# Will this change to a Trainium2 kernel pass its check?

The kernel runs 3 model parts in a row (gemma, jetmoe, whisper) on the 8 cores of one Trainium2 chip. It is written with Tile and Bass and kept as a source tree under src/, which a build step joins into one file. The check builds it, runs it in the instruction-level simulator with the race detector on, and compares the outputs with a reference. The source before the change passes.

## The change

~~~diff
--- a/src/gemma/finish.py
+++ b/src/gemma/finish.py
@@ -5,13 +5,10 @@
 from src.gemma.config import D
 NEXT_D, NEXT_EPS = 2048, 1e-5
 LEAD = 2
-PIECES = [(0, 0, SPLIT), (1, 0, SPLIT)]
+PIECES = [(0, 640), (640, SPLIT)]
 def open_gather(kit):
-    every, at = [], 0
-    for k, (_, lo, hi) in enumerate(PIECES):
-        n = hi - lo + (LEAD if k == 0 else 0)
-        every.append(kit.arena.tile("x3_all", [P, 4, n], BF16, at=at))
-        at += -(-n * 8 // 32) * 32
+    first = LEAD + PIECES[0][1]
+    every = [kit.arena.tile("x3_all", [P, 8, n], BF16, at=at) for n, at in ((first, 0), (SPLIT - PIECES[0][1], 16 * first))]
     kit.exchange.open(every)
     kit.keep(x3_all=every)
 def finish(kit):
@@ -31,14 +28,14 @@
     total = norms.pair_sum(nc, arena, kit.consts, 4, small[:, 5:6])
     norms.rstd(nc, kit.consts, small[:, 6:7], total[:], NEXT_D, NEXT_EPS)
     norms.split_float(nc, x3[:, 0:1], x3[:, 1:2], small[:, 6:7])
-    for k, (h, lo, hi) in enumerate(PIECES):
-        lead = LEAD if k == 0 else 0
-        send = x3[64 * h : 64 * h + 64, LEAD + lo - lead : LEAD + hi]
-        kit.exchange.gather(kit["x3_all"][k][:], send, "R (j p) f -> S (R p) j f", {"j": 4})
+    for k, (lo, hi) in enumerate(PIECES):
+        send = x3[:, LEAD + lo - (LEAD if k == 0 else 0) : LEAD + hi]
+        kit.exchange.gather(kit["x3_all"][k][:], send, "R (k p) f -> S (R p) k f", {"k": 8})
     kit.keep(x3=rows)
 def store(kit):
     out = kit.outs[0].rearrange("(j p) d -> p j d", p=P)
-    for (h, lo, hi), piece in zip(PIECES, kit["x3_all"]):
-        first = h * SPLIT + lo
-        kit.nc.sync.dma_start(out=out[:, :, first : first + hi - lo], in_=piece[:, :, lo - hi :])
+    for (lo, hi), piece in zip(PIECES, kit["x3_all"]):
+        for h in range(2):
+            first = h * SPLIT + lo
+            kit.nc.sync.dma_start(out=out[:, :, first : first + hi - lo], in_=piece[:, 4 * h : 4 * h + 4, lo - hi :])
 
--- a/src/jetmoe/combine.py
+++ b/src/jetmoe/combine.py
@@ -16,8 +16,13 @@
         for i, lo, width in parts_of(D, h):
             cols = slice(h * SPLIT + lo, h * SPLIT + lo + width)
             ps = kit.arena.bank(banks[(3 * h + i) % len(banks)], [P, width])
-            group(nc, ps[:], [(lhsT, rhs[:, cols]) for lhsT, rhs in pairs])
-            nc.vector.tensor_tensor(send[:, lo : lo + width], ps[:], extra[:, max(0, j - 1), cols], op=ALU.add)
+            products, more = [(lhsT, rhs[:, cols]) for lhsT, rhs in pairs], extra[:, max(0, j - 1), cols]
+            if j == 0:
+                group(nc, ps[:], products)
+                nc.vector.tensor_tensor(send[:, lo : lo + width], ps[:], more, op=ALU.add)
+            else:
+                group(nc, ps[:], [*products, (kit.consts.ident[:], more)])
+                nc.scalar.copy(out=send[:, lo : lo + width], in_=ps[:])
             if i == 2:
                 self.sums.send(j, h, send)
             yield
@@ -29,7 +34,7 @@
     def tail(self):
         for j in range(1, BLOCKS):
             for h in range(2):
-                yield from self.piece(j, h, (4, 5))
+                yield from self.piece(j, h, (5, 6))
         self.kit.stream.free("j_sd", "j_extra1")
     def fold(self, blocks, banks):
         return self.sums.fold([(j, h) for j in blocks for h in range(2)], banks)
--- a/src/jetmoe/finish.py
+++ b/src/jetmoe/finish.py
@@ -16,6 +16,7 @@
     for i, acc in enumerate(sums):
         cols = slice(i * STEP, (i + 1) * STEP)
         kit.nc.vector.tensor_tensor(x4[:, cols], acc[:], x4[:, cols], op=ALU.add)
+    gather_all(kit)
 def gather_all(kit):
     x4, every = kit["x4"], kit["x4_all"]
     for half in range(2):
--- a/src/jetmoe/gather.py
+++ b/src/jetmoe/gather.py
@@ -13,16 +13,19 @@
         self.hTe = self.kit.arena.tile("j_hTe", [P, DC, SLOTS], BF16)
         self.evac = Evacuate(self.kit.nc, "va")
         self.kit.keep(j_hTe=self.hTe)
-    def normalize(self, k, half, lo, hi):
-        nc, piece = self.kit.nc, self.kit["x3_all"][k]
+    def normalize(self, k, lo, hi):
+        nc, piece, blocks = self.kit.nc, self.kit["x3_all"][k], []
+        lead = piece.shape[2] - (hi - lo)
         if k == 0:
-            nc.vector.tensor_tensor(self.scale[:], piece[:, :, 0], piece[:, :, 1], op=ALU.add)
-        first, lead = half * SPLIT + lo, piece.shape[2] - (hi - lo)
-        n = min(hi - lo, D - first)
-        for j in range(4):
-            out, rows = self.h[:, j, first : first + n], piece[:, j, lead : lead + n]
-            nc.vector.tensor_scalar(out, rows, self.scale[:, j : j + 1], None, op0=ALU.mult)
-        return range(first // P, (first + n) // P)
+            nc.vector.tensor_tensor(self.scale[:], piece[:, :4, 0], piece[:, :4, 1], op=ALU.add)
+        for half in range(2):
+            first = half * SPLIT + lo
+            n = min(hi - lo, D - first)
+            for j in range(4):
+                out, rows = self.h[:, j, first : first + n], piece[:, 4 * half + j, lead : lead + n]
+                nc.vector.tensor_scalar(out, rows, self.scale[:, j : j + 1], None, op0=ALU.mult)
+            blocks += range(first // P, (first + n) // P)
+        return blocks
     def gather(self, c):
         kit, nc = self.kit, self.kit.nc
         ps = kit.arena.bank(c % 4, [P, SLOTS])
--- a/src/schedule.py
+++ b/src/schedule.py
@@ -100,9 +100,7 @@
     return combine
 def whisper(kit, combine):
     self_attn.attend(kit)
-    moe_finish.tail(kit, combine.fold([1, 2, 3], (5, 6, 7)))
     whisper_setup.open_cross(kit)
-    moe_finish.gather_all(kit)
-    cross_attn.attend(kit)
+    cross_attn.attend(kit, lambda: moe_finish.tail(kit, combine.fold([1, 2, 3], (5, 6, 7))))
     whisper_mlp.run(kit)
 
--- a/src/whisper/cross_attn.py
+++ b/src/whisper/cross_attn.py
@@ -3,12 +3,13 @@
 from src.whisper import rows
 from src.whisper.config import DC, E, HC, HEADS, N, SCALE, head
 MAX_AT, LOW_AT, ROW = HC + HEADS, HC + 2 * HEADS, HC + 3 * HEADS
-def attend(kit):
+def attend(kit, before_scores):
     nc, arena, stream = kit.nc, kit.arena, kit.stream
     hT = rows.normed_turned(kit, kit["w_x5"][:], "w_g_c", "w_b_c")
     kit.keep(w_xc=rows.plus_bias(kit, "w_xc", kit["w_x5"][:], "w_b_co"))
     qT = queries(kit, stream.take("w_cq"), hT)
     stream.free("w_cq")
+    before_scores()
     om = arena.tile("w_om", [N, ROW], BF16)
     high = om[:, MAX_AT : MAX_AT + HEADS]
     maxima(kit, qT, high)
--- a/src/whisper/rows.py
+++ b/src/whisper/rows.py
@@ -11,17 +11,19 @@
     return turned(kit, "w_hT", hn[:], kit[bias], kit[gain])
 def turned(kit, name, rows, bias, gain=None):
     nc, arena = kit.nc, kit.arena
-    flipped = arena.bank(0, [P, DC, N], BF16)
     columns = rows.rearrange("t (p c) -> t c p", c=DC)
-    for c in range(DC):
-        nc.tensor.transpose(flipped[:, c, :], columns[:, c, :], kit.consts.ident[:N, :N])
     out = arena.tile(name, [P, DC, N], BF16)
-    evac = Evacuate(nc, "va")
-    for c in range(DC):
-        if gain is None:
-            evac.shifted(out[:, c, :], flipped[:, c, :], bias[:, c : c + 1])
-        else:
-            evac.affine(out[:, c, :], flipped[:, c, :], gain[:, c : c + 1], bias[:, c : c + 1])
+    for engine, bank, first, last in (("a", 4, 0, 4), ("v", 0, 4, DC)):
+        flipped = arena.bank(bank, [P, last - first, N], BF16)
+        for c in range(first, last):
+            nc.tensor.transpose(flipped[:, c - first, :], columns[:, c, :], kit.consts.ident[:N, :N])
+        evac = Evacuate(nc, engine)
+        for c in range(first, last):
+            args = out[:, c, :], flipped[:, c - first, :]
+            if gain is None:
+                evac.shifted(*args, bias[:, c : c + 1])
+            else:
+                evac.affine(*args, gain[:, c : c + 1], bias[:, c : c + 1])
     return out
 def full_width(kit, pairs, first_bank):
     out = []
--- a/src/whisper/self_attn.py
+++ b/src/whisper/self_attn.py
@@ -5,9 +5,8 @@
 def project(kit):
     nc, arena, stream = kit.nc, kit.arena, kit.stream
     x = kit["w_x"][:N, :]
-    hT = rows.normed_turned(kit, x, "w_g_a", "w_b_a", fill=4)
+    hT = rows.normed_turned(kit, x, "w_g_a", "w_b_a", fill=2)
     kit.stream.resume(kit["w_stats_read"])
-    kit.keep(w_xa=rows.plus_bias(kit, "w_xa", x, "w_b_o"))
     qT = rows.heads(kit, "w_qT", stream.take("w_q"), hT, kit["w_b_q"], 1)
     kT = rows.heads(kit, "w_kT", stream.take("w_k"), hT, kit["w_b_k"], 2)
     v = arena.tile("w_v", [N, HC], BF16)
@@ -41,7 +40,7 @@
     nc, arena = kit.nc, kit.arena
     qT, kT, v = project(kit)
     p = softmax(kit, qT, kT)
-    kit.fill(5)
+    kit.fill(4)
     flipped = arena.bank(3, [P, HEADS, N], BF16)
     for i in range(HEADS):
         nc.tensor.transpose(flipped[:N, i, :], p[:, i, :], kit.consts.ident[:N, :N])
@@ -58,6 +57,7 @@
         Evacuate(nc, "v").shifted(send[:n, m, :], mix[:n, m, :], kit["w_b_v"][:n, m : m + 1])
     every, y_all = kit["w_mixT_all"], kit["w_y_all"]
     kit.exchange.gather(every[:], send[:].rearrange("p m t -> p (m t)"), "R p f -> S p R f")
+    kit.keep(w_xa=rows.plus_bias(kit, "w_xa", kit["w_x"][:N, :], "w_b_o"))
     kit.fill(6)
     mixT = every[:].rearrange("p r (m t) -> p r m t", m=3)
     w = kit.stream.take("w_o")
~~~

## Review

The diff moves moe_finish.tail and gather_all from whisper() in src/schedule.py into cross_attn.attend, and changes the fill counts 4, 5 to 2, 4. Which steps surround whisper() in src/schedule.py, and how is kit.fill fed?

~~~text
$ cat -n src/schedule.py | sed -n '1,80p'
1	from src.common import consts
2	from src.common.arena import Arena
3	from src.common.consts import Consts
4	from src.common.exchange import Exchange
5	from src.common.kit import Kit
6	from src.common.stream import RING_BYTES, Stream
7	from src.common.types import AF, BF16, P
8	from src.common.vectors import Vectors
9	from src.gemma import finish, mlp, plan, post, qkv, setup
10	from src.gemma.attention import Attention
11	from src.jetmoe import experts, overflow, routing
12	from src.jetmoe import finish as moe_finish
13	from src.jetmoe import plan as moe_plan
14	from src.jetmoe.combine import Combine
15	from src.jetmoe.gather import Rows
16	from src.jetmoe.shared import Shared
17	from src.whisper import cross_attn, memory, self_attn
18	from src.whisper import mlp as whisper_mlp
19	from src.whisper import plan as whisper_plan
20	from src.whisper import setup as whisper_setup
21	STAGES = ["setup", *plan.STAGES, *moe_plan.STAGES, *whisper_plan.STAGES, "end"]
22	HANDOVER = [
23	    ("x3", (2 + 1152) * 2, "g_out", "j_out"),
24	    ("x3_all", 18496, "g_down", "j_shared"),
25	    ("x4_all", 4 * 2048 * 2, "w_cross", "w_cross"),
26	]
27	def all_buffers():
28	    return consts.BUFFERS + plan.BUFFERS + moe_plan.BUFFERS + whisper_plan.BUFFERS + HANDOVER
29	def all_loads(ins, extra):
30	    whisper = whisper_plan.loads(ins)
31	    moe, late = moe_plan.loads(ins, extra)
32	    return plan.loads(ins, whisper[:2]) + moe + whisper[2:5] + [late] + whisper[5:]
33	def run(tc, ctx, ins, outs):
34	    nc = tc.nc
35	    arena = Arena(tc, ctx, STAGES, all_buffers(), RING_BYTES)
36	    extra = nc.dram_tensor("extra", [P, 4, 2048], BF16)
37	    stream = Stream(tc, arena, all_loads(ins, extra))
38	    kit = Kit(tc, nc, ins, outs, arena, Consts(nc, arena), stream, Exchange(tc), Vectors(nc, arena))
39	    kit.keep(j_extra=extra)
40	    with tc.manual_schedule():
41	        gemma(kit)
42	        whisper(kit, jetmoe(kit))
43	        kit.exchange.close()
44	def gemma(kit):
45	    setup.load_x(kit)
46	    setup.first_loads(kit)
47	    kit.stream.fill()
48	    setup.load_own(kit)
49	    kit.consts.finish()
50	    setup.masks(kit)
51	    qkv.project(kit)
52	    kit.keep(w_banks=(4, 7))
53	    kit.filler = memory.steps(kit)
54	    whisper_setup.load_first(kit)
55	    kit.fill()
56	    setup.late_loads(kit)
57	    routing.load(kit)
58	    whisper_setup.early(kit)
59	    Attention(kit).run()
60	    post.after_attention(kit)
61	    kit.fill(3)
62	    routing.route(kit)
63	    whisper_setup.load(kit)
64	    kit.keep(g_gm2=kit.vectors.ready("g_gm2", 1.0))
65	    overflow.clear(kit)
66	    kit.keep(w_banks=(0, 1))
67	    mlp.up(kit)
68	    whisper_setup.constants(kit)
69	    mlp.down(kit)
70	    kit.tc.mark_branch_hint_location(overflow.LABEL)
71	    finish.finish(kit)
72	    kit.fill(99)
73	def jetmoe(kit):
74	    rows = Rows(kit)
75	    overflow.overflow(kit, rows, finish.PIECES)
76	    rows.start()
77	    side = Shared(kit, rows.h)
78	    for k, piece in enumerate(finish.PIECES):
79	        for c in rows.normalize(k, *piece):
80	            rows.gather(c)
~~~

Line 25 of src/schedule.py gives x4_all the stage w_cross alone, and PIECES goes to overflow.overflow at line 75. Those lines showed kit.filler set from memory.steps at line 53 but not the inside of fill. What are the rest of jetmoe(kit) and the order in whisper()?

~~~text
$ cat -n src/schedule.py | sed -n '78,108p'
78	    for k, piece in enumerate(finish.PIECES):
79	        for c in rows.normalize(k, *piece):
80	            rows.gather(c)
81	            last = side.turn(c)
82	    kit.stream.finished("gemma")
83	    kit.stream.resume(last)
84	    finish.store(kit)
85	    for _ in side.hidden("head", 0, P, (6, 7)):
86	        pass
87	    experts.up(kit)
88	    combine = Combine(kit)
89	    combine.sums.open(*whisper_setup.self_buffers(kit))
90	    whisper_setup.bias_rows(kit)
91	    experts.down(kit)
92	    combine.head()
93	    kit.filler = side.hidden("tail", P, 4 * P, (0, 1))
94	    kit.fill(2)
95	    moe_finish.head(kit, combine.fold([0], (5, 6, 7)))
96	    kit.fill(2)
97	    kit.fill()
98	    kit.nc.scalar.preload_act_table(AF.Exp)
99	    kit.filler = combine.tail()
100	    return combine
101	def whisper(kit, combine):
102	    self_attn.attend(kit)
103	    moe_finish.tail(kit, combine.fold([1, 2, 3], (5, 6, 7)))
104	    whisper_setup.open_cross(kit)
105	    moe_finish.gather_all(kit)
106	    cross_attn.attend(kit)
107	    whisper_mlp.run(kit)
~~~

The diff makes moe_finish.tail end in gather_all, called through before_scores in cross_attn. Which arena tiles do tail and gather_all take in src/jetmoe/finish.py, and are their waits shown there?

~~~text
$ cat -n src/jetmoe/finish.py | sed -n '1,50p'
1	from src.common.reduce import SPLIT, STEP
2	from src.common.types import ALU, BF16, P
3	from src.jetmoe.config import D
4	NEXT_D = 1280
5	def head(kit, sums):
6	    nc, arena, x3 = kit.nc, kit.arena, kit["x3"]
7	    x4 = arena.tile("x4", [P, SPLIT], BF16)
8	    for i, acc in enumerate(sums):
9	        cols = slice(i * STEP, (i + 1) * STEP)
10	        nc.vector.tensor_tensor(x4[:, cols], acc[:], x3[:, cols], op=ALU.add)
11	    for half, (lo, n) in enumerate(((0, SPLIT), (SPLIT, NEXT_D - SPLIT))):
12	        kit.exchange.gather(kit["w_x"][:, lo : lo + n], x4[64 * half : 64 * half + 16, :n], "R p f -> S (R p) f")
13	    kit.keep(x4=x4)
14	def tail(kit, sums):
15	    x4 = kit["x4"]
16	    for i, acc in enumerate(sums):
17	        cols = slice(i * STEP, (i + 1) * STEP)
18	        kit.nc.vector.tensor_tensor(x4[:, cols], acc[:], x4[:, cols], op=ALU.add)
19	def gather_all(kit):
20	    x4, every = kit["x4"], kit["x4_all"]
21	    for half in range(2):
22	        n = (SPLIT, D - SPLIT)[half]
23	        out = every[:, :, half * SPLIT : half * SPLIT + n]
24	        kit.exchange.gather(out, x4[64 * half : 64 * half + 64, :n], "R (j p) f -> S (R p) j f", {"j": 4})
25	    kit.nc.sync.dma_start(out=kit.outs[1].rearrange("(j p) d -> p j d", p=P), in_=every[:])
~~~

Lines 14-18 of src/jetmoe/finish.py show tail folding into x4, and 19-25 gather_all writing x4_all and storing it on the sync queue; neither shows its waits. The diff lowers fill counts in src/whisper/self_attn.py; does a final fill of combine.tail() remain there?

~~~text
$ cat -n src/whisper/self_attn.py | sed -n '1,80p'
1	from src.common.matmul import Evacuate, group
2	from src.common.types import AF, ALU, AX, BF16, F32, P
3	from src.whisper import rows
4	from src.whisper.config import DC, E, HC, HEADS, N, SCALE, head
5	def project(kit):
6	    nc, arena, stream = kit.nc, kit.arena, kit.stream
7	    x = kit["w_x"][:N, :]
8	    hT = rows.normed_turned(kit, x, "w_g_a", "w_b_a", fill=4)
9	    kit.stream.resume(kit["w_stats_read"])
10	    kit.keep(w_xa=rows.plus_bias(kit, "w_xa", x, "w_b_o"))
11	    qT = rows.heads(kit, "w_qT", stream.take("w_q"), hT, kit["w_b_q"], 1)
12	    kT = rows.heads(kit, "w_kT", stream.take("w_k"), hT, kit["w_b_k"], 2)
13	    v = arena.tile("w_v", [N, HC], BF16)
14	    ps, w = arena.bank(3, [P, HC]), stream.take("w_v")
15	    group(nc, ps[:N, :], [(hT[:, c, :], w[:, c, :]) for c in range(DC)])
16	    Evacuate(nc, "a").copy(v[:], ps[:N, :])
17	    stream.free("w_q", "w_k", "w_v")
18	    return qT, kT, v
19	def softmax(kit, qT, kT):
20	    nc, arena = kit.nc, kit.arena
21	    banks = [arena.bank(1 + i, [P, 3, N]) for i in range(2)]
22	    for h in range(HEADS):
23	        r, m = head(h)
24	        nc.tensor.matmul(banks[h % 2][:N, m, :], qT[r, m, :], kT[r, m, :], start=True, stop=True)
25	    s = arena.tile("w_s", [N, 2, HEADS, N], F32)
26	    small = arena.tile("w_small", [N, 4, HEADS], F32)
27	    s0, s1 = s[:, 0], s[:, 1]
28	    for odd, n in ((0, 3), (1, 2)):
29	        mask = kit["w_mask"][:].unsqueeze(1).to_broadcast([N, n, N])
30	        out = s0[:, 3 * odd : 3 * odd + n, :]
31	        nc.vector.scalar_tensor_tensor(out, banks[odd][:N, :n, :], SCALE, mask, op0=ALU.mult, op1=ALU.add)
32	    nc.vector.tensor_reduce(out=small[:, 0, :], in_=s0, axis=AX.X, op=ALU.max)
33	    nc.vector.tensor_tensor(s1, s0, small[:, 0, :].unsqueeze(2).to_broadcast([N, HEADS, N]), op=ALU.subtract)
34	    nc.scalar.activation(out=s0, in_=s1, func=AF.Exp)
35	    nc.vector.tensor_reduce(out=small[:, 1, :], in_=s0, axis=AX.X, op=ALU.add)
36	    nc.vector.reciprocal(small[:, 2, :], small[:, 1, :])
37	    p = arena.tile("w_p", [N, HEADS, N], BF16)
38	    nc.vector.tensor_tensor(p[:], s0, small[:, 2, :].unsqueeze(2).to_broadcast([N, HEADS, N]), op=ALU.mult)
39	    return p
40	def attend(kit):
41	    nc, arena = kit.nc, kit.arena
42	    qT, kT, v = project(kit)
43	    p = softmax(kit, qT, kT)
44	    kit.fill(5)
45	    flipped = arena.bank(3, [P, HEADS, N], BF16)
46	    for i in range(HEADS):
47	        nc.tensor.transpose(flipped[:N, i, :], p[:, i, :], kit.consts.ident[:N, :N])
48	    pT = arena.tile("w_pT", [N, HEADS, N], BF16)
49	    nc.vector.tensor_copy(out=pT[:], in_=flipped[:N])
50	    mix = arena.bank(0, [P, 3, N])
51	    send = arena.tile("w_mixT", [P, 3, N], BF16)
52	    nc.gpsimd.memset(send[:], 0.0)
53	    for h in range(HEADS):
54	        r, m = head(h)
55	        i = h // 2 + 3 * (h % 2)
56	        nc.tensor.matmul(mix[r, m, :], v[:, h * E : (h + 1) * E], pT[:, i, :], start=True, stop=True)
57	    for m, n in enumerate((P, P, 64)):
58	        Evacuate(nc, "v").shifted(send[:n, m, :], mix[:n, m, :], kit["w_b_v"][:n, m : m + 1])
59	    every, y_all = kit["w_mixT_all"], kit["w_y_all"]
60	    kit.exchange.gather(every[:], send[:].rearrange("p m t -> p (m t)"), "R p f -> S p R f")
61	    kit.fill(6)
62	    mixT = every[:].rearrange("p r (m t) -> p r m t", m=3)
63	    w = kit.stream.take("w_o")
64	    pairs = [(mixT[:n, 2 * g, m, :], w[:n, 3 * g + m, :]) for g in range(4) for m, n in enumerate((P, P, 64))]
65	    rows.slice_to_all(kit, y_all, pairs, 0, 1)
66	    kit.stream.free("w_o")
67	    kit.fill(99)
68	    kit.keep(w_x5=rows.add_rows(kit, "w_x5", y_all, kit["w_xa"]))
~~~

Line 67 of src/whisper/self_attn.py still has kit.fill(99), so the smaller fill counts leave no combine.tail() step undone before the fold. Line 10, the w_xa tile, moves behind line 60. From Combine.piece in the diff: how do self.sums.send and sums.fold place buffers, and is a wait written there?

~~~text
$ cat -n src/common/reduce.py | sed -n '1,60p'
1	from src.common.types import BF16, CORES, F32, P
2	SPLIT, STEP = 1152, 384
3	BLOCKS = 4
4	def half_width(width, h):
5	    return min(SPLIT, width - h * SPLIT)
6	def parts_of(width, h):
7	    return [(i, i * STEP, min(STEP, half_width(width, h) - i * STEP)) for i in range(3)]
8	def buffers(layer, first, last, sends=3, columns=SPLIT):
9	    return [(f"{layer}_send", sends * columns * 2, first, last), (f"{layer}_recv", 2 * BLOCKS * SPLIT * 2, first, last)]
10	class RowSums:
11	    def __init__(self, kit, layer, width, sends=3):
12	        self.kit, self.layer, self.width, self.sends = kit, layer, width, sends
13	        self.recv = {}
14	        for j in range(BLOCKS):
15	            for h in range(2):
16	                part = kit.arena.tile(f"{layer}_recv", [P, half_width(width, h)], BF16, part=2 * j + h, parts=2 * BLOCKS)
17	                self.recv[j, h] = part
18	        self.acc = None
19	    def open(self, *others):
20	        self.kit.exchange.open([*self.recv.values(), *others], len(self.recv) + 2 * len(others))
21	    def send_tile(self, j, h):
22	        return self.kit.arena.tile(f"{self.layer}_send", [P, half_width(self.width, h)], BF16, part=(2 * j + h) % self.sends, parts=self.sends)
23	    def send(self, j, h, rows):
24	        self.kit.exchange.scatter(self.recv[j, h][:], rows[:], "R (S p) f -> S (R p) f")
25	    def fold(self, steps, banks, first=True, last=True):
26	        kit = self.kit
27	        if first:
28	            self.acc = [kit.arena.bank(b, [P, STEP], F32) for b in banks]
29	        for k, (j, h) in enumerate(steps):
30	            for i, lo, n in parts_of(self.width, h):
31	                lhsT, rhs = kit.consts.fold[:, h * BLOCKS + j, :], self.recv[j, h][:, lo : lo + n]
32	                self.last = kit.nc.tensor.matmul(self.acc[i][:, :n], lhsT, rhs, start=first and k == 0, stop=last and k == len(steps) - 1)
33	        return self.acc
34	class ColumnSums(RowSums):
35	    def __init__(self, kit, layer, width, sends=2):
36	        self.kit, self.layer, self.width, self.sends = kit, layer, width, sends
37	        self.recv = {}
38	        for i in range(3):
39	            for h in range(2):
40	                self.recv[h, i] = kit.arena.tile(f"{layer}_recv", [P, BLOCKS, STEP], BF16, part=2 * i + h, parts=6)
41	        self.acc = None
42	    def send_tile(self, h, i):
43	        return self.kit.arena.tile(f"{self.layer}_send", [P, BLOCKS, STEP], BF16, part=(2 * i + h) % self.sends, parts=self.sends)
44	    def send(self, h, i, rows):
45	        flat = (t[:].rearrange("p j c -> p (j c)") for t in (self.recv[h, i], rows))
46	        self.kit.exchange.scatter(*flat, "R (S p) f -> S (R p) f")
47	    def fold(self, h, i, bank):
48	        kit = self.kit
49	        if h == 0:
50	            self.acc = [*(self.acc or []), kit.arena.bank(bank, [P, STEP], F32)]
51	        for j in range(BLOCKS):
52	            lhsT, rhs = kit.consts.fold[:, h * BLOCKS + j, :], self.recv[h, i][:, j, :]
53	            kit.nc.tensor.matmul(self.acc[i][:], lhsT, rhs, start=(h, j) == (0, 0), stop=(h, j) == (1, BLOCKS - 1))
~~~

Lines 23-33 of src/common/reduce.py show that send goes through kit.exchange.scatter into recv and that fold is plain PE matmuls on banks, with no wait written there. Where does the exchange have its openings, and who else calls it?

~~~text
$ grep -rnE 'exchange\.|sem|wait|def (open|gather|scatter|close|fill|finished|resume|free|take)|pair_sum|x3_all|x4_all|PIECES' src
src/jetmoe/finish.py:12:        kit.exchange.gather(kit["w_x"][:, lo : lo + n], x4[64 * half : 64 * half + 16, :n], "R p f -> S (R p) f")
src/jetmoe/finish.py:19:def gather_all(kit):
src/jetmoe/finish.py:20:    x4, every = kit["x4"], kit["x4_all"]
src/jetmoe/finish.py:24:        kit.exchange.gather(out, x4[64 * half : 64 * half + 64, :n], "R (j p) f -> S (R p) j f", {"j": 4})
src/jetmoe/gather.py:17:        nc, piece = self.kit.nc, self.kit["x3_all"][k]
src/jetmoe/gather.py:26:    def gather(self, c):
src/whisper/cross_attn.py:21:    kit.exchange.gather(kit["w_om_all"][:], om[:], "R p f -> S p R f")
src/whisper/config.py:6:PIECES = ((0, 512), (512, 1024), (1024, 1280))
src/whisper/mlp.py:4:from src.whisper.config import D, DC, FC, N, PIECES
src/whisper/mlp.py:27:    for ps, (lo, hi) in zip(parts, PIECES):
src/whisper/mlp.py:29:    kit.exchange.scatter(recv[:], send[:], "R (S p) c -> S (R p) c")
src/whisper/mlp.py:34:    for i, (lo, hi) in enumerate(PIECES):
src/whisper/mlp.py:39:    kit.exchange.gather(every[:], total[:], "R p f -> S (R p) f")
src/whisper/setup.py:34:def open_cross(kit):
src/whisper/setup.py:37:        x4_all=arena.tile("x4_all", [P, 4, 2048], BF16),
src/whisper/setup.py:43:    names = ("x4_all", "w_om_all", "w_y2_all", "w_yrecv", "w_y3_all")
src/whisper/setup.py:44:    kit.exchange.open([kit[n] for n in names], len(names) + 1)
src/whisper/rows.py:4:from src.whisper.config import D, DC, EPS, N, PIECES
src/whisper/rows.py:8:    read = norms.layer_norm(nc, kit.consts, arena.tile("w_stats", [N, 26], F32), x, PIECES, hn[:], EPS)
src/whisper/rows.py:28:    for i, (lo, hi) in enumerate(PIECES):
src/whisper/rows.py:38:    kit.exchange.gather(every[:], y[:], "R p f -> S p R f")
src/whisper/self_attn.py:60:    kit.exchange.gather(every[:], send[:].rearrange("p m t -> p (m t)"), "R p f -> S p R f")
src/schedule.py:24:    ("x3_all", 18496, "g_down", "j_shared"),
src/schedule.py:25:    ("x4_all", 4 * 2048 * 2, "w_cross", "w_cross"),
src/schedule.py:43:        kit.exchange.close()
src/schedule.py:75:    overflow.overflow(kit, rows, finish.PIECES)
src/schedule.py:78:    for k, piece in enumerate(finish.PIECES):
src/gemma/mlp.py:34:    evac, waiting = Evacuate(nc, "av"), []
src/gemma/mlp.py:45:        waiting.append((h, i))
src/gemma/mlp.py:47:            sums.fold(*waiting[0], 5 + waiting[0][1])
src/gemma/mlp.py:48:            waiting.pop(0)
src/gemma/mlp.py:51:    for h, i in waiting:
src/gemma/finish.py:8:PIECES = [(0, 0, SPLIT), (1, 0, SPLIT)]
src/gemma/finish.py:9:def open_gather(kit):
src/gemma/finish.py:11:    for k, (_, lo, hi) in enumerate(PIECES):
src/gemma/finish.py:13:        every.append(kit.arena.tile("x3_all", [P, 4, n], BF16, at=at))
src/gemma/finish.py:15:    kit.exchange.open(every)
src/gemma/finish.py:16:    kit.keep(x3_all=every)
src/gemma/finish.py:31:    total = norms.pair_sum(nc, arena, kit.consts, 4, small[:, 5:6])
src/gemma/finish.py:34:    for k, (h, lo, hi) in enumerate(PIECES):
(74 lines in all)
~~~

The grep was cut at 40 lines and did not show the exchange's own file, but it puts open_cross at src/whisper/setup.py:34, with one open for five buffers. The diff now runs the fold and x4 add after it. Which tiles does open_cross place, and what does self_buffers open?

~~~text
$ cat -n src/whisper/setup.py | sed -n '1,60p'
1	from src.common.types import ALU, BF16, CORES, F32, P
2	from src.whisper.config import D, DC, FC, HC, HEADS, N
3	from src.whisper.plan import COLUMNS, RAGGED, ROWS
4	def load(kit):
5	    v, ins = kit.vectors, kit.ins
6	    for n in RAGGED[1:]:
7	        v.blocks(f"w_{n}", ins[f"whisper_{n}"], 3, 64)
8	    for n in COLUMNS:
9	        v.columns(f"w_{n}", ins[f"whisper_{n}"], DC)
10	    v.blocks("w_b_up", ins["whisper_b_up"], FC)
11	def load_first(kit):
12	    kit.vectors.blocks(f"w_{RAGGED[0]}", kit.ins[f"whisper_{RAGGED[0]}"], 3, 64)
13	def early(kit):
14	    kit.keep(w_b_ck=kit.vectors.ready("w_b_ck"))
15	def constants(kit):
16	    kit.keep(**{f"w_{n}": kit.vectors.ready(f"w_{n}") for n in (*COLUMNS, *RAGGED[1:], "b_up")})
17	    mask = kit.arena.tile("w_mask", [N, N], F32)
18	    kit.nc.gpsimd.memset(mask[:], 0.0)
19	    kit.nc.gpsimd.affine_select(out=mask[:], in_=mask[:], compare_op=ALU.is_ge, fill=-1e9, base=0, pattern=[[-1, N]], channel_multiplier=1)
20	    kit.keep(w_mask=mask)
21	def bias_rows(kit):
22	    for n in ROWS:
23	        t = kit.arena.tile(f"w_{n}", [N, D], BF16)
24	        kit.nc.gpsimd.dma_start(out=t[:], in_=kit.ins[f"whisper_{n}"][:].partition_broadcast(N))
25	        kit.keep(**{f"w_{n}": t})
26	def self_buffers(kit):
27	    arena = kit.arena
28	    kit.keep(
29	        w_x=arena.tile("w_x", [P, D], BF16),
30	        w_mixT_all=arena.tile("w_mixT_all", [P, CORES, 3 * N], BF16),
31	        w_y_all=arena.tile("w_y_all", [N, CORES, 160], BF16),
32	    )
33	    return kit["w_x"], kit["w_mixT_all"], kit["w_y_all"]
34	def open_cross(kit):
35	    arena = kit.arena
36	    kit.keep(
37	        x4_all=arena.tile("x4_all", [P, 4, 2048], BF16),
38	        w_om_all=arena.tile("w_om_all", [N, CORES, 3 * HEADS + HC], BF16),
39	        w_y2_all=arena.tile("w_y2_all", [N, CORES, 160], BF16),
40	        w_yrecv=arena.tile("w_yrecv", [P, D], BF16),
41	        w_y3_all=arena.tile("w_y3_all", [P, D], BF16),
42	    )
43	    names = ("x4_all", "w_om_all", "w_y2_all", "w_yrecv", "w_y3_all")
44	    kit.exchange.open([kit[n] for n in names], len(names) + 1)
~~~

The tiles of open_cross are placed by stage while the fold now reads j_recv after it, and w_hT, w_xa and the x3_all parts move too. Over which stages does src/jetmoe/plan.py place its buffers?

~~~text
$ grep -rnE 'STAGES|^    \(?\[?\(?"|buffers\(|\("[a-z_0-9]+", .*"[a-z_]+", "[a-z_]+"' src/jetmoe/plan.py
5:STAGES = ["j_over", "j_gather", "j_shared", "j_up", "j_down", "j_sum", "j_out"]
7:    ("j_gates", 16, "g_up", "j_over"),
8:    ("j_place", 16, "g_up", "j_over"),
9:    ("j_total", 32, "g_up", "j_over"),
10:    ("j_gates_bf", 8, "setup", "g_up"),
11:    ("j_route", 32 * 4, "g_up", "g_up"),
12:    ("j_count", 64, "g_up", "g_up"),
13:    ("j_tri", 512, "g_up", "g_up"),
14:    ("j_iota", SLOTS * 4, "g_up", "g_up"),
15:    ("j_pick", 4 * SLOTS * 2, "g_up", "j_gather"),
16:    ("j_weigh", 4 * SLOTS * 2, "g_up", "g_up"),
17:    ("j_back", 2 * T * 2, "g_up", "w_self"),
18:    ("j_gm", DC * 4, "g_up", "j_shared"),
19:    ("j_gm_bf", DC * 2, "setup", "g_up"),
20:    ("j_scale", 16, "j_over", "j_gather"),
21:    ("j_h", 4 * D * 2, "j_over", "j_shared"),
22:    ("j_hTe", DC * SLOTS * 2, "j_gather", "j_up"),
23:    ("j_hT", DC * T * 2, "j_gather", "j_out"),
24:    ("j_act", 4 * 1024, "j_shared", "j_out"),
25:    ("j_hid_head", 2 * 128 * 2, "j_shared", "j_sum"),
26:    ("j_hid_tail", 2 * 384 * 2, "j_sum", "w_self"),
27:    ("j_hid", FC * SLOTS * 2, "j_up", "j_down"),
28:    ("j_yT", 2 * 3 * SLOTS * 2, "j_down", "j_down"),
29:    ("j_y", 2 * D * 2, "j_up", "w_self"),
30:    *buffers("j", "j_down", "w_self"),
33:    ("x4", SPLIT * 2, "j_out", "w_cross"),
39:    gate, up, down, sd = (ins[f"jetmoe_w_{n}"] for n in ("gate", "up", "down", "sd"))
~~~

Line 30 of src/jetmoe/plan.py ends j_send and j_recv at w_self, while the changed fold reads j_recv after open_cross takes x4_all, which line 25 of src/schedule.py places at w_cross. How does src/common/arena.py place buffers over stages and give them bytes?

~~~text
$ cat -n src/common/arena.py | sed -n '1,80p'
1	import random
2	from concourse import bass
3	from src.common.types import BF16, F32, P, size_of
4	SBUF_BYTES = 207 * 1024
5	BANK_BYTES = 2048
6	BANKS = 8
7	def place_in_order(buffers, start):
8	    placed, at, top = [], {}, start
9	    for name, size, first, last in buffers:
10	        size = -(-size // 32) * 32
11	        offset = start
12	        for lo, hi in sorted((o, o + s) for o, s, f, l in placed if f <= last and first <= l):
13	            if offset + size <= lo:
14	                break
15	            offset = max(offset, hi)
16	        placed.append((offset, size, first, last))
17	        at[name], top = (offset, size), max(top, offset + size)
18	    return at, top
19	def lay_out(buffers, start, limit):
20	    assert len({b[0] for b in buffers}) == len(buffers) and all(b[2] <= b[3] for b in buffers)
21	    chance, best = random.Random(1), None
22	    for turn in range(2000):
23	        spread = turn % 40 / 20
24	        order = sorted(buffers, key=lambda b: -b[1] * (b[3] - b[2] + 1) ** (turn % 3 / 4) * (1 + chance.random() * spread))
25	        at, top = place_in_order(order, start)
26	        if top <= limit:
27	            return at
28	        best = min(top, best or top)
29	    raise AssertionError(f"arena: the buffers do not fit ({best} > {limit})")
30	class Arena:
31	    def __init__(self, tc, ctx, stages, buffers, ring_bytes):
32	        index = {s: i for i, s in enumerate(stages)}
33	        self.ring_at = 0
34	        self.at = lay_out([(n, b, index[f], index[l]) for n, b, f, l in buffers], ring_bytes, SBUF_BYTES)
35	        self.pool = ctx.enter_context(tc.tile_pool(name="arena", bufs=1))
36	        self.psum = ctx.enter_context(tc.tile_pool(name="banks", bufs=1, space=bass.MemoryType.PSUM))
37	        self.made = 0
38	    def _tag(self, name):
39	        self.made += 1
40	        return f"{name}_{self.made}"
41	    def tile(self, name, shape, dtype, part=0, parts=1, at=0):
42	        offset, size = self.at[name]
43	        step = size // parts // 32 * 32
44	        assert at % 32 == 0 and at + size_of(shape, dtype) <= step, (name, shape, step)
45	        tag = self._tag(name)
46	        return self.pool.tile(list(shape), dtype, name=tag, tag=tag, offset=offset + part * step + at)
47	    def raw(self, name, offset, shape, dtype):
48	        tag = self._tag(name)
49	        return self.pool.tile(list(shape), dtype, name=tag, tag=tag, offset=offset)
50	    def bank(self, i, shape=(P, 512), dtype=F32, banks=1):
51	        assert size_of(shape, dtype) <= banks * BANK_BYTES and i + banks <= BANKS
52	        tag = self._tag(f"bank{i}")
53	        return self.psum.tile(list(shape), dtype, name=tag, tag=tag, offset=i * BANK_BYTES)
~~~

Lines 7-27 and 41-46 of src/common/arena.py place each buffer first-fit by its stages, so j_recv (ends at w_self) and x4_all (w_cross) may share bytes, with offset given to pool.tile. What do the docs say of a tile whose bytes were given to a newer tile and that is read later?

~~~text
$ grep -rnE 'overlap|released|stale|[Dd]eadlock|offset: ?(int|Optional)|manual_schedule' docs
(library or docs, not printed)
~~~

That grep did not state the rule; lines 167-169 of docs/SKILL.md name offset placement and point to the section on why Tile makes an instruction wait in programming-models/02-tile.md. Does that page say what happens to reads of a tile once an overlapping one is placed?

~~~text
$ grep -rnE 'offset=|overlapp|same bytes|its bytes|[Dd]eadlock' docs/programming-models/02-tile.md
grep: docs/programming-models/02-tile.md: No such file or directory
~~~

That grep found no such file, so the rule for a read of an overlapped tile stays unshown. The imports at line 4 of src/schedule.py name src/common/exchange.py. What does open touch when it publishes x4_all before the fold, and what do gather and scatter wait for?

~~~text
$ cat -n src/common/exchange.py | sed -n '1,80p'
1	from src.common.types import CORES
2	GROUPS = [list(range(CORES))]
3	class Exchange:
4	    def __init__(self, tc):
5	        self.tc, self.context, self.cc, self.used = tc, None, None, 0
6	    def open(self, outs, sems=None):
7	        self.close()
8	        sems = len(outs) if sems is None else sems
9	        self.context = self.tc.collective(replica_groups=GROUPS, shared_outs=[o[:] for o in outs], sems=sems)
10	        self.cc, self.used = self.context.__enter__(), 0
11	    def close(self):
12	        if self.context is not None:
13	            self.context.__exit__(None, None, None)
14	            self.context = None
15	    def _sem(self):
16	        self.used += 1
17	        return self.cc.sems[self.used - 1]
18	    def scatter(self, recv, send, pattern):
19	        sem = self._sem()
20	        inc = self.cc.remote_dma_broadcast_einops(recv, send, remote_sem=sem, rearrange=pattern, sizes={"S": CORES})
21	        self.cc.wait_inc(sem, inc, acquire=[recv])
22	    def gather(self, recv, send, pattern, sizes=None):
23	        sem = self._sem()
24	        inc = self.cc.remote_dma_broadcast_einops(recv, send, remote_sem=sem, repeat=pattern, sizes=sizes or {})
25	        self.cc.wait_inc(sem, inc, acquire=[recv])
~~~

Lines 6-10 of src/common/exchange.py show open closing the old collective and publishing the new tiles as shared_outs; gather and scatter call cc.wait_inc right after the send, with acquire on recv. Layout offsets and Tile's rule for an overlapped tile were not shown and stay open. Does the changed order, with the fold behind open_cross, block?

## Verdict

1. The change moves combine.fold([1, 2, 3]) and the x4 addition from before open_cross to after the queries in cross_attn.attend. 2. Before, line 103 of src/schedule.py read j_recv before line 104 opened the cross tiles. Line 30 of src/jetmoe/plan.py ends j_recv at w_self, and it was not extended. 3. Now open_cross (src/whisper/setup.py:34-44) takes x4_all, staged at w_cross (src/schedule.py:25), and publishes it through exchange.open before fold (src/common/reduce.py:31-32) reads j_recv. place_in_order (src/common/arena.py:7-18) lets these stages share bytes, first-fit from the lowest offset, so overlap of the 18432-byte j_recv with x4_all or another cross tile is likely; the offsets were not computed. 4. The new tile then likely waits for j_recv's last reader, while that reader stands behind the open and the queries. This weighs most and likely ends in a deadlock; a bad read is the alternative, as Tile's rule was not read. 5. kit.fill(99) (src/whisper/self_attn.py:67) still drains combine.tail(), so every send precedes the fold. 6. Semaphores: each transfer takes its own (src/common/exchange.py:15-25), and x4's two gathers stay first after open_cross. 7. x3_all fits: 16 * 642 = 10272, plus 8 * 512 * 2 = 8192, gives 18464, below 18496. 8. Open, weighed as lesser: banks 4, 5 and 6, the w_xa move, the overflow caller of PIECES, and the dtype of extra.

Forecast: deadlock.

## The check

~~~text
tile_stack_gemma_jetmoe_whisper.py: 39 modules, 1807 lines
E   concourse.bass_interp.DeadlockException: Deadlock detected!
E   Tile x4_all_728_4999 (needed by I-5004, InstRemoteDMABroadcastHostgenTriggerAnt from src/common/exchange.py:10) is waiting for a slot of tag 'x4_all_728' (without tag= or offset=, a tile's tag is its name) of pool 'arena' (bufs=1); live tiles on the bytes of that tag's free slots: j_recv_610_4090, j_recv_611_4091, j_recv_612_4092, j_recv_613_4093, j_recv_614_4094, j_recv_615_4095.
E   If tiles on the same bytes must be live at the same time, give one of them other bytes, for example with offset= or a larger ring window.
Core 0 deadlocked waiting for tile slot x4_all_728_4999 (space=SB, bytes=2097152, tag=Some("x4_all_728_arena_95")) in I-5004
(cores stuck: [0]; every core's waits and its program are in check.log)
1 failed
~~~

## Finding the cause

The build answered that the order blocks: x4_all waits at src/common/exchange.py:10 for six j_recv parts. Line 30 of src/jetmoe/plan.py ends j_recv and j_send at w_self through one call. Which other buffers reach w_cross there?

~~~text
$ cat -n src/jetmoe/plan.py | sed -n '1,60p'
1	from src.common.reduce import SPLIT, buffers
2	from src.common.stream import Load, blocked
3	from src.jetmoe.config import D, DC, FC, SB, SLOTS, T
4	from src.jetmoe.overflow import BUFFERS as OVERFLOW
5	STAGES = ["j_over", "j_gather", "j_shared", "j_up", "j_down", "j_sum", "j_out"]
6	BUFFERS = [
7	    ("j_gates", 16, "g_up", "j_over"),
8	    ("j_place", 16, "g_up", "j_over"),
9	    ("j_total", 32, "g_up", "j_over"),
10	    ("j_gates_bf", 8, "setup", "g_up"),
11	    ("j_route", 32 * 4, "g_up", "g_up"),
12	    ("j_count", 64, "g_up", "g_up"),
13	    ("j_tri", 512, "g_up", "g_up"),
14	    ("j_iota", SLOTS * 4, "g_up", "g_up"),
15	    ("j_pick", 4 * SLOTS * 2, "g_up", "j_gather"),
16	    ("j_weigh", 4 * SLOTS * 2, "g_up", "g_up"),
17	    ("j_back", 2 * T * 2, "g_up", "w_self"),
18	    ("j_gm", DC * 4, "g_up", "j_shared"),
19	    ("j_gm_bf", DC * 2, "setup", "g_up"),
20	    ("j_scale", 16, "j_over", "j_gather"),
21	    ("j_h", 4 * D * 2, "j_over", "j_shared"),
22	    ("j_hTe", DC * SLOTS * 2, "j_gather", "j_up"),
23	    ("j_hT", DC * T * 2, "j_gather", "j_out"),
24	    ("j_act", 4 * 1024, "j_shared", "j_out"),
25	    ("j_hid_head", 2 * 128 * 2, "j_shared", "j_sum"),
26	    ("j_hid_tail", 2 * 384 * 2, "j_sum", "w_self"),
27	    ("j_hid", FC * SLOTS * 2, "j_up", "j_down"),
28	    ("j_yT", 2 * 3 * SLOTS * 2, "j_down", "j_down"),
29	    ("j_y", 2 * D * 2, "j_up", "w_self"),
30	    *buffers("j", "j_down", "w_self"),
31	    *OVERFLOW,
32	    *[(f"j_{n}2{i}", 4 * 512 * 2, "g_out", "j_up") for n in ("gate", "up") for i in range(2)],
33	    ("x4", SPLIT * 2, "j_out", "w_cross"),
34	]
35	COLUMN_GROUPS = ((0, 9), (9, 18), (18, 22))
36	HOME = ((2, 0), (2, 1))
37	DOWN = ((0, 12), (12, 22))
38	def loads(ins, extra):
39	    gate, up, down, sd = (ins[f"jetmoe_w_{n}"] for n in ("gate", "up", "down", "sd"))
40	    shared = lambda part: [blocked(f"j_{w}{i}{part}", ins[f"jetmoe_w_{w}"], 8 * i, 8) for i in range(2) for w in ("sg", "su")]
41	    out, ahead = shared("head"), []
42	    for g, (lo, hi) in enumerate(COLUMN_GROUPS):
43	        for i in range(4):
44	            for n, w in (("gate", gate), ("up", up)):
45	                at_home = (g, i) in HOME
46	                load = blocked(f"j_{n}{g}{i}", w[0], 4 * i, 4, (lo * 128, hi * 128), home=f"j_{n}{g}{i}" if at_home else None, after="gemma")
47	                (ahead if at_home else out).append(load)
48	    behind = [w.name for w in out].index("j_gate10")
49	    out[behind:behind] = ahead
50	    out += [blocked(f"j_down{i}", down[0], 2 * i, 2) for i in range(FC // 2)]
51	    out.append(Load("j_sd", sd[:SB, :].rearrange("(c p) n -> p c n", c=1), 1, D, rows=SB))
52	    out.append(Load("j_extra0", extra[:, :1, :], 1, D))
53	    return out + shared("tail"), Load("j_extra1", extra[:, 1:, :], 3, D)
~~~

The whisper plan places tiles at w_cross beside x4_all. Do w_xa and w_x span the stages where the changed code uses them, and which bytes are taken at w_cross?

~~~text
$ cat -n src/whisper/plan.py | sed -n '1,70p'
1	from src.common.stream import Load, blocked, striped
2	from src.whisper.config import D, DC, FC, FRAMES, HC, HEADS, N
3	STAGES = ["w_self", "w_cross", "w_co", "w_mlp"]
4	COLUMNS = ("g_a", "b_a", "g_c", "b_c", "g_m", "b_m", "b_cv")
5	RAGGED = ("b_ck", "b_q", "b_k", "b_v", "b_cq")
6	ROWS = ("b_o", "b_co", "b_down")
7	BUFFERS = [
8	    *[(f"w_{n}_bf", DC * 2, "g_qkv", "g_down") for n in (*COLUMNS, *RAGGED, "b_up")],
9	    *[(f"w_{n}", DC * 4, "g_down", "w_mlp") for n in (*COLUMNS, *RAGGED[1:], "b_up")],
10	    ("w_b_ck", 12, "g_attn", "g_out"),
11	    *[(f"w_{n}", D * 2, "j_down", "w_mlp") for n in ROWS],
12	    ("w_mask", N * 4, "g_down", "w_self"),
13	    ("w_wck", DC * HC * 2, "g_front", "g_out"),
14	    ("w_wcv", DC * HC * 2, "g_front", "g_out"),
15	    ("w_frames", 3 * D * 2, "g_qkv", "g_post"),
16	    ("w_memT", DC * FRAMES, "g_attn", "g_out"),
17	    ("w_cK", HEADS * FRAMES * 2, "g_qkv", "w_cross"),
18	    ("w_cV", 6 * HEADS * 65 * 2, "g_qkv", "w_cross"),
19	    ("w_x", D * 2, "j_down", "w_self"),
20	    ("w_stats", 3 * 6 * 4 + 32, "w_self", "w_mlp"),
21	    ("w_hn", D * 2, "w_self", "w_mlp"),
22	    ("w_hT", DC * N * 2, "w_self", "w_mlp"),
23	    ("w_qT", 3 * N * 2, "w_self", "w_self"),
24	    ("w_kT", 3 * N * 2, "w_self", "w_self"),
25	    ("w_v", HC * 2, "w_self", "w_self"),
26	    ("w_s", 2 * HEADS * N * 4, "w_self", "w_self"),
27	    ("w_p", HEADS * N * 2, "w_self", "w_self"),
28	    ("w_pT", HEADS * N * 2, "w_self", "w_self"),
29	    ("w_small", 4 * HEADS * 4, "w_self", "w_self"),
30	    ("w_mixT", 3 * N * 2, "w_self", "w_self"),
31	    ("w_mixT_all", 8 * 3 * N * 2, "j_down", "w_self"),
32	    ("w_y", 2 * 160 * 2, "w_self", "w_co"),
33	    ("w_y_all", D * 2, "j_down", "w_self"),
34	    ("w_xa", D * 4, "w_self", "w_self"),
35	    ("w_x5", D * 4, "w_self", "w_cross"),
36	    ("w_xc", D * 4, "w_cross", "w_co"),
37	    ("w_cq", HEADS * N * 2, "w_cross", "w_cross"),
38	    ("w_cpT", 2 * 6 * N * 2, "w_cross", "w_cross"),
39	    ("w_om", 340 * 2, "w_cross", "w_cross"),
40	    ("w_om_all", 8 * 340 * 2, "w_cross", "w_co"),
41	    ("w_merge", 6 * 8 * HEADS * 4, "w_co", "w_co"),
42	    ("w_part", 8 * HC * 4, "w_co", "w_co"),
43	    ("w_mix", D * 2, "w_co", "w_co"),
44	    ("w_mixT2", DC * N * 2, "w_co", "w_co"),
45	    ("w_y2_all", D * 2, "w_cross", "w_co"),
46	    ("w_x6", D * 4, "w_co", "w_mlp"),
47	    ("w_xm", D * 4, "w_mlp", "w_mlp"),
48	    ("w_hidT", FC * N * 2, "w_mlp", "w_mlp"),
49	    ("w_ysend", D * 2, "w_mlp", "w_mlp"),
50	    ("w_yrecv", D * 2, "w_cross", "w_mlp"),
51	    ("w_ysum", D * 2, "w_mlp", "w_mlp"),
52	    ("w_y3_all", D * 2, "w_cross", "w_mlp"),
53	    ("w_end", D * 2, "w_mlp", "w_mlp"),
54	]
55	def loads(ins):
56	    w = {n: ins[f"whisper_w_{n}"] for n in ("q", "k", "v", "o", "cq", "ck", "cv", "co", "up", "down")}
57	    out = [striped(f"w_{n}", w[n], 0, DC, home=f"w_w{n}") for n in ("ck", "cv")]
58	    out += [striped(f"w_{n}", w[n], 0, DC) for n in ("q", "k", "v")]
59	    groups = w["o"].rearrange("(g r) n -> g r n", g=4)
60	    parts = [(lambda t, g=g: t[:, 3 * g : 3 * g + 2], groups[g, :256, :].rearrange("(m p) n -> p m n", p=128)) for g in range(4)]
61	    parts += [(lambda t, g=g: t[:64, 3 * g + 2], groups[g, 256:, :]) for g in range(4)]
62	    out.append(Load("w_o", None, 12, 160, parts=parts))
63	    out += [striped(f"w_{n}", w[n], 0, DC) for n in ("cq", "co")]
64	    out += [striped(f"w_up{i}", w["up"], 5 * i, 5) for i in range(2)]
65	    out += [blocked(f"w_down{i}", w["down"], 3 * i, (3, 2)[i]) for i in range(2)]
66	    return out
~~~

Lines 19 and 34 of src/whisper/plan.py keep w_x and w_xa at w_self, which holds for the moved w_xa; several tiles reach w_cross. The whole sum was not worked out, as the ring size is not shown. Which banks do the queries and scores use around before_scores in src/whisper/cross_attn.py?

~~~text
$ cat -n src/whisper/cross_attn.py | sed -n '1,60p'
1	from src.common.matmul import Evacuate, group
2	from src.common.types import AF, ALU, AX, BF16, CORES, F32, P
3	from src.whisper import rows
4	from src.whisper.config import DC, E, HC, HEADS, N, SCALE, head
5	MAX_AT, LOW_AT, ROW = HC + HEADS, HC + 2 * HEADS, HC + 3 * HEADS
6	def attend(kit, before_scores):
7	    nc, arena, stream = kit.nc, kit.arena, kit.stream
8	    hT = rows.normed_turned(kit, kit["w_x5"][:], "w_g_c", "w_b_c")
9	    kit.keep(w_xc=rows.plus_bias(kit, "w_xc", kit["w_x5"][:], "w_b_co"))
10	    qT = queries(kit, stream.take("w_cq"), hT)
11	    stream.free("w_cq")
12	    before_scores()
13	    om = arena.tile("w_om", [N, ROW], BF16)
14	    high = om[:, MAX_AT : MAX_AT + HEADS]
15	    maxima(kit, qT, high)
16	    out = arena.bank(0, [P, HEADS, E + 1])
17	    for h in range(HEADS):
18	        one_head(kit, h, qT, out)
19	    flat = out[:N].rearrange("p h e -> p (h e)")
20	    nc.vector.tensor_copy(out=om[:, :MAX_AT], in_=flat)
21	    nc.vector.tensor_tensor(om[:, LOW_AT:], out[:N, :, E], om[:, :MAX_AT].rearrange("p (h e) -> p h e", h=HEADS)[:, :, E], op=ALU.subtract)
22	    kit.exchange.gather(kit["w_om_all"][:], om[:], "R p f -> S p R f")
23	    output(kit, kit["w_om_all"], kit["w_y2_all"])
24	def queries(kit, w, hT):
25	    ps = kit.arena.bank(1, [P, 3, N])
26	    qT = kit.arena.tile("w_cq", [E + 1, HEADS, N], BF16)
27	    evac = Evacuate(kit.nc, "av")
28	    for m, n in enumerate((P, P, 64)):
29	        group(kit.nc, ps[:n, m, :], [(w[:, c, m * P : m * P + n], hT[:, c, :]) for c in range(DC)])
30	    for h in range(HEADS):
31	        r, m = head(h)
32	        evac.shifted(qT[:E, h, :], ps[r, m, :], kit["w_b_cq"][r, m : m + 1])
33	    return qT
34	def maxima(kit, qT, high):
35	    nc, arena, cK = kit.nc, kit.arena, kit["w_cK"]
36	    low = arena.bank(1, [P, HEADS, N])
37	    for h in range(HEADS):
38	        s = arena.bank((2, 4, 6)[h % 3], [P, 2, 512], banks=2)
39	        for half in range(2):
40	            nc.tensor.matmul(s[:N, half, :384], qT[:E, h, :], cK[:E, h, half * 384 : half * 384 + 384], start=True, stop=True)
41	        nc.vector.tensor_reduce(out=high[:, h : h + 1], in_=s[:N, :, :384], axis=AX.XY, op=ALU.max)
42	    for h in range(HEADS):
43	        nc.tensor.matmul(low[E : E + 1, h, :], high[:, h : h + 1], kit.consts.ident[:N, :N], start=True, stop=True)
44	    nc.scalar.mul(out=qT[E : E + 1], in_=low[E : E + 1], mul=-1.0)
45	def one_head(kit, h, qT, out):
46	    nc, arena, cK, cV = kit.nc, kit.arena, kit["w_cK"], kit["w_cV"]
47	    s = arena.bank((2, 4, 6)[h % 3], [P, 2, 512], banks=2)
48	    for f in range(6):
49	        at = f % 3 * N
50	        nc.tensor.matmul(s[:, f // 3, at : at + N], cK[:, h, f * P : (f + 1) * P], qT[:, h, :], start=True, stop=True)
51	    pT = arena.tile("w_cpT", [P, 2, 3 * N], BF16, part=h % 2, parts=2)
52	    nc.scalar.activation(out=pT[:], in_=s[:, :, : 3 * N], func=AF.Exp, scale=SCALE)
53	    group(nc, out[:N, h, :], [(pT[:, f // 3, f % 3 * N : f % 3 * N + N], cV[:, f, h, :]) for f in range(6)])
54	def merge(kit, om):
55	    nc, arena = kit.nc, kit.arena
56	    work = arena.tile("w_merge", [N, 6, CORES * HEADS], F32)
57	    high, low_sums = (om[:, :, at : at + HEADS].rearrange("p (g b) h -> p g b h", b=2) for at in (MAX_AT, LOW_AT))
58	    parts = om[:, :, :MAX_AT].rearrange("p r (h e) -> p r h e", h=HEADS)
59	    sums = parts[:, :, :, E].rearrange("p (g b) h -> p g b h", b=2)
60	    total = work[:, 4].rearrange("p (g b h) -> p g b h", b=2, h=HEADS)
~~~

The fix would move an end stage in one plan line, so its cost in bytes matters. How large is RING_BYTES, and what calls buffers()?

~~~text
$ grep -rnE 'RING_BYTES|buffers\(|^(D|FRAMES|N|HC|HEADS|FC|SLOTS|T)\b.*=' src
src/jetmoe/config.py:1:T, D, HIDDEN, SHARED = 512, 2048, 2816, 1408
src/jetmoe/config.py:3:FC = HIDDEN // 128
src/jetmoe/config.py:4:SLOTS = 160
src/jetmoe/plan.py:30:    *buffers("j", "j_down", "w_self"),
src/whisper/config.py:1:N, D, HEADS, E, FRAMES = 96, 1280, 5, 64, 768
src/whisper/config.py:3:HC = HEADS * E
src/whisper/config.py:4:FC = 5120 // 8 // 128
src/whisper/setup.py:26:def self_buffers(kit):
src/schedule.py:6:from src.common.stream import RING_BYTES, Stream
src/schedule.py:27:def all_buffers():
src/schedule.py:35:    arena = Arena(tc, ctx, STAGES, all_buffers(), RING_BYTES)
src/schedule.py:89:    combine.sums.open(*whisper_setup.self_buffers(kit))
src/gemma/config.py:1:T, D, E, HIDDEN = 512, 2304, 256, 9216
src/gemma/config.py:3:FC = HIDDEN // 8 // 128
src/gemma/plan.py:36:    *buffers("g_o", "g_attn", "g_fold", 4),
src/gemma/plan.py:45:    *buffers("g_d", "g_down", "g_down", 2, 4 * STEP),
src/common/reduce.py:8:def buffers(layer, first, last, sends=3, columns=SPLIT):
src/common/stream.py:3:RING_BYTES = 100 * 1024
src/common/stream.py:24:            if at + w.bytes > RING_BYTES:
~~~

The cross stage opens bank 1 in queries and banks 2 to 7 after before_scores, in src/whisper/cross_attn.py lines 25-47, so the fold's banks 5 to 7 are asked for in between. RING_BYTES is 100 * 1024, and src/common/reduce.py holds buffers. Does keeping j_recv to w_cross, with j_send left at w_self, remove the wait and still fit?

The message says that the x4_all slot, needed by the instruction of src/common/exchange.py:10, is held by six live j_recv parts: the parts for blocks 1 to 3 and both halves. src/jetmoe/plan.py:30 ends j_recv at w_self and src/schedule.py:25 starts x4_all at w_cross, and the arena gave both the same bytes. The change to src/schedule.py put combine.fold([1, 2, 3]) in the before_scores call at src/whisper/cross_attn.py:12, behind open_cross. The fold's matmuls at src/common/reduce.py:31-32 are the pending readers of those parts. The collective opened by open_cross waits for their release; under `tc.manual_schedule()` each engine keeps its written order, and on PE the readers stand behind the queries, which need the layer norm's GpSimd step written behind the opening, so neither can go on. Before the change the fold preceded open_cross.

~~~diff
--- a/src/jetmoe/plan.py
+++ b/src/jetmoe/plan.py
@@ -27,7 +27,7 @@
     ("j_hid", FC * SLOTS * 2, "j_up", "j_down"),
     ("j_yT", 2 * 3 * SLOTS * 2, "j_down", "j_down"),
     ("j_y", 2 * D * 2, "j_up", "w_self"),
-    *buffers("j", "j_down", "w_self"),
+    *[(n, size, first, "w_cross" if n == "j_recv" else last) for n, size, first, last in buffers("j", "j_down", "w_self")],
     *OVERFLOW,
     *[(f"j_{n}2{i}", 4 * 512 * 2, "g_out", "j_up") for n in ("gate", "up") for i in range(2)],
     ("x4", SPLIT * 2, "j_out", "w_cross"),
~~~

The arena likely still fits, because only 18432 bytes are added at w_cross. j_recv and x4_all then lie on different bytes, the scheduler should no longer stop at src/common/exchange.py:10, and the check likely passes; a second fault in the new bank use remains possible.

~~~text
tile_stack_gemma_jetmoe_whisper.py: 39 modules, 1807 lines
Relative error of output 0 in the simulator: 6.087e-03
Relative error of output 1 in the simulator: 7.199e-03
Relative error of output 2 in the simulator: 8.683e-03
1 passed
~~~

## Why

The change to src/schedule.py moves combine.fold([1, 2, 3]), which reads j_recv, behind open_cross, which places x4_all. src/jetmoe/plan.py:30 ended j_recv at w_self and src/schedule.py:25 starts x4_all at w_cross, so the arena could let them share bytes. The build deadlocked: x4_all, needed by an instruction from src/common/exchange.py:10, waited for bytes on which six j_recv parts were live. With j_recv alone kept to w_cross and the fold still behind open_cross, the check passed.

In these runs the build deadlocked with the fold behind open_cross and j_recv planned to end before x4_all's stage; the check passed with the fold first on those stages, and with it behind once j_recv lasted to w_cross.

Read before the verdict: src/schedule.py:1-80, src/schedule.py:78-108, src/jetmoe/finish.py:1-50, src/whisper/self_attn.py:1-80, src/common/reduce.py:1-60, src/whisper/setup.py:1-60, src/common/arena.py:1-80, src/common/exchange.py:1-80.
